# Will this change to a Trainium2 kernel pass its check?

The kernel runs 3 model parts in a row (gemma, jetmoe, whisper) on the 8 cores of one Trainium2 chip. It is written with Tile and Bass and kept as a source tree under src/, which a build step joins into one file. The check builds it, runs it in the instruction-level simulator with the race detector on, and compares the outputs with a reference. The source before the change passes.

## The change

~~~diff
--- a/src/common/exchange.py
+++ b/src/common/exchange.py
@@ -73,15 +73,16 @@
         every = [piece for parity in range(2) for _, pieces in moves(parity) for piece in pieces]
         self._sent(lane, 16, [src for _, src in every])
         self.cc.wait_inc(arrived, 16, acquire=[dst for dst, _ in every])
-    def to_root(self, parts):
+    def to_root(self, parts, everyone=False):
         arrivals = [self._begin(False)[0] for _ in parts]
         for core in arms(self.tc, [POOL]):
             for arrived, (slot, src, landing) in zip(arrivals, parts):
-                if core.rank:
+                if core.rank or everyone:
                     how = dict(dma_engine_mask=core.engines_to(0), **core.target(0))
                     self.cc.remote_dma(slot(core.rank), src, remote_sem=arrived, local_sem=None, **how)
-                else:
-                    self.cc.wait_inc(arrived, increments_to_root(), acquire=landing)
+            for arrived, (slot, src, landing) in zip(arrivals, parts):
+                if not core.rank:
+                    self.cc.wait_inc(arrived, increments_to_root(everyone), acquire=landing)
         self._sent()
     def _settle_oldest(self):
         lane = self.unread[0][0]
--- a/src/common/ring.py
+++ b/src/common/ring.py
@@ -10,9 +10,9 @@
         self.fed, self.freed, self.issued = sems.ring("fed", n), sems.get("freed"), sems.get("issued")
         self.n, self.pieces, self.slots = n, list(pieces), {}
         self.used = {}
-    def feed(self, name, numbers):
+    def feed(self, name, numbers, after=None):
         sync = self.nc.sync
-        with section(self.tc, name) as done:
+        with section(self.tc, name, after) as done:
             done(self.issued, 1, *(self.slots[slot] for slot in sorted({i % self.n for i in numbers})))
             sync.sem_inc(self.issued, 1)
             for i in numbers:
--- a/src/common/topology.py
+++ b/src/common/topology.py
@@ -24,11 +24,11 @@
     for arm in tc.SwitchCoreId(engines, n=ARMS):
         yield Core(arm)
 @cache
-def increments_to_root():
+def increments_to_root(everyone):
     sums = {}
     for i in range(ARMS):
         core = Core(ArmIdentity(i, n=ARMS))
-        if core.rank:
+        if core.rank or everyone:
             chip = (core.arm.node_id_4, core.arm.logical // N_CORES)
             sums[chip] = sums.get(chip, 0) + core.engines_to(0).bit_count()
     (total,) = set(sums.values())
--- a/src/gemma/down.py
+++ b/src/gemma/down.py
@@ -24,7 +24,7 @@
     k.ex_out.scatter_blocks(k.got[t][:], part[:])
 def finish(k, t):
     nc, r, got, pair = k.nc, k.r[t], k.got[t], k.pair
-    combine(nc, got[:, 0:4, :], got[:, 0:4, :], got[:, 4:8, :], ALU.add)
+    k.arrived = combine(nc, got[:, 0:4, :], got[:, 0:4, :], got[:, 4:8, :], ALU.add)
     combine(nc, pair[:], got[:, 0:2, :], got[:, 2:4, :], ALU.add)
     combine(nc, k.y2[:], pair[:, 0, :], pair[:, 1, :], ALU.add)
     nc.vector.tensor_tensor_reduce(
--- a/src/jetmoe/body.py
+++ b/src/jetmoe/body.py
@@ -36,21 +36,23 @@
         "squares:0 transpose:0 gather:0 take:0",
         "squares:1 transpose:1 gather:1 take:1 norms:0:2 preload:silu products:0",
         "activate:0 products:1 activate:1",
-        "squares:2 transpose:2 gather:2 take:2 norms:2:3 products:2 activate:2",
+        "squares:2 transpose:2 gather:2 take:2 norms:2:3 turn:0 turn:1 products:2 activate:2 turn:2",
     )
     play(k, order[step], STAGES)
+    if step == TB - 1:
+        k.hidden = shared_gather_send(k, slice(0, step * P))
 def last_tile(k):
     take_tile(k, TB - 1)
     play(k, f"norms:{TB - 1}:{TB} prepare_scales scales gathered:{ND - 1}:{ND}", STAGES)
+def connect_hidden(k):
+    k.hidden_tiles()
+    k.ex_hidden = open_exchange(k, [k.hs_all], 4, 0, "b", patient=False)
 def connect(k, following):
     k.received_tiles(following)
-    remote = [k.hs_all, k.s_recv, *k.y_recv, k.following]
+    remote = [k.s_recv, *k.y_recv, k.following]
     k.ex = open_exchange(k, remote, SENDS, 7, "a", patient=False)
 def shared_expert(k):
-    order = f"""
-        products:3 turn:0 gathered:0:4 turn:1 load_slots gathered:4:8 turn:2 gathered:8:{BLOCKS_BEFORE}
-    """
-    play(k, order, STAGES)
+    play(k, f"products:3 gathered:0:4 load_slots gathered:4:{BLOCKS_BEFORE}", STAGES)
 def gate_section(k, p):
     nc = k.nc
     with section(k.tc, "gate") as done:
@@ -100,11 +102,11 @@
 def routed_expert(k):
     p = k.p
     gate_section(k, p)
-    hidden = shared_gather_send(k)
+    k.hidden += shared_gather_send(k, slice((TB - 1) * P, TB * P))
     load_window_starts(k)
     up_start_section(k, p)
-    for arrival in hidden:
-        k.ex.arrive(arrival)
+    for arrival in k.hidden:
+        k.ex_hidden.arrive(arrival)
     up_section(k, p)
     k.free("hs_all")
 def overflow_check(k):
--- a/src/jetmoe/combine.py
+++ b/src/jetmoe/combine.py
@@ -24,21 +24,22 @@
         pairs = [(k.weigh[:, u, :], k.y_recv[i][:, u, cols]) for u in range(2)]
         accumulate(k.nc, ob, pairs, start=False, skip_group_check=True)
     for cols, ob, which in sum_places(k, g):
-        take(k.nc, which, k.near[i][0:OWN, 0, cols], ob)
+        take(k.nc, which, k.own[i][:, cols], ob)
 def collect(k):
-    def part(i, near, far):
+    def part(i, own, near, far):
         def slot(rank):
             if rank < IN_SBUF[i]:
                 return near[ts(rank % 2, OWN), rank // 2, :]
             return far[ts(rank - IN_SBUF[i], OWN), :]
-        return slot, near[0:OWN, 0, :], [near[:]] + ([far[:, :]] if far is not None else [])
+        return slot, own[:], [near[:]] + ([far[:, :]] if far is not None else [])
     look_back(k.nc, k.following, on=POOL)
-    k.ex_root.to_root([part(i, *both) for i, both in enumerate(zip(k.near, k.far))])
+    k.ex_root.to_root([part(i, *three) for i, three in enumerate(zip(k.own, k.near, k.far))], everyone=True)
+    k.free("own")
 def hand_on(k, i):
     cols, width = batch_columns(i), k.following.shape[1]
     if cols.start < width:
         n = min(cols.stop, width) - cols.start
-        hand_over(k.ex, k.following, k.near[i][0:OWN:TB, 0, 0:n], slice(cols.start, cols.start + n))
+        hand_over(k.ex, k.following, k.own[i][0:OWN:TB, 0:n], slice(cols.start, cols.start + n))
 def store(k):
     for core in arms(k.tc, [SP]):
         for i, (near, far) in enumerate(zip(k.near, k.far)) if core.rank == 0 else ():
--- a/src/jetmoe/config.py
+++ b/src/jetmoe/config.py
@@ -32,7 +32,7 @@
 SEND_BEHIND = 2 * N_PIECES + COMPLETE[0] + 1
 FSJ = FSL // 16
 DSL = D // N_CORES
-SENDS = 3 + len(BATCHES) + 2
+SENDS = 1 + len(BATCHES) + 2
 def batch_columns(i):
     first, (last, n) = GROUPS[BATCHES[i][0]][0], GROUPS[BATCHES[i][-1]]
     return slice(first * P, (last + n) * P)
--- a/src/jetmoe/layer.py
+++ b/src/jetmoe/layer.py
@@ -25,21 +25,22 @@
         self.squares = []
         self.sg_s = self.small("sg_s", [P, FSL], F32)
         self.hs = [self.tile(region, f"hs{b}", [P, FSL]) for b, region in enumerate(("small", "small", "more"))]
+    def hidden_tiles(self):
+        self.hsT, self.hs_all = self.tile("hsT", "hsT", [P, 2, T]), self.tile("hs_all", "hs_all", [P, FSJ, T])
     def received_tiles(self, following):
         self.free("gates")
         self.following = self.tile("next", "next_x", following)
         tile = self.tile
-        self.hs_all = tile("hs_all", "hs_all", [P, FSJ, T])
         self.s_recv = tile("s_recv", "s_recv", [OWN, D])
         self.y_recv = [tile("y_recv", f"y_recv{i}", [P, 2, batch_width(i)]) for i in range(len(BATCHES))]
-        self.hsT = tile("hsT", "hsT", [P, 2, T])
         self.hs_last = tile("last", "hs_last", [P, FSL])
         self.sg_last = tile("last", "sg_last", [P, FSL], F32)
         self.s_send = tile("s_send", "s_send", [P, TB, DSL])
     def finished_tiles(self):
-        self.near, self.far = [], []
+        self.own, self.near, self.far = [], [], []
         for i, in_sbuf in enumerate(IN_SBUF):
             n, rows = batch_width(i), T - in_sbuf * OWN
+            self.own.append(self.tile("own", f"own{i}", [OWN, n]))
             self.near.append(self.tile("near", f"near{i}", [P, in_sbuf // 2, n]))
             self.far.append(self.nc.dram_tensor(f"far{i}", [rows, n], BF16) if rows else None)
         self.finished = [*self.near, *(far[:, :] for far in self.far if far is not None)]
--- a/src/jetmoe/overflow.py
+++ b/src/jetmoe/overflow.py
@@ -115,8 +115,8 @@
 def replace_rows(k, total):
     for here, there in owned(k, total):
         k.nc.sync.dma_start(out=here, in_=there)
-    for i, near in enumerate(k.near):
-        k.nc.vector.tensor_copy(near[0:OWN, 0, :], k.dense_own[:, batch_columns(i)])
+    for i, own in enumerate(k.own):
+        k.nc.vector.tensor_copy(own[:], k.dense_own[:, batch_columns(i)])
     x = k.tile("dense", "dense_next", k.following.shape, F32)
     k.nc.sync.dma_start(out=x[:], in_=total[0 : x.shape[0], 0 : x.shape[1]])
     k.nc.vector.tensor_copy(k.following[:], x[:])
--- a/src/jetmoe/plan.py
+++ b/src/jetmoe/plan.py
@@ -15,6 +15,7 @@
     s_recv=area("H2", 0, 4096),
     y_recv=area("A B", 0, 8192),
     near=area("E", 0, 8704),
+    own=area("H2", 19520, 4096),
     sg=area("H2", 4736, 14784),
     hid=area("D1", 0, 7392),
     yw=area("D1", 7392, 8192),
--- a/src/jetmoe/shared.py
+++ b/src/jetmoe/shared.py
@@ -38,14 +38,14 @@
     copy = take(nc, ACT, k.hsT[0:FSB, 1, ts(b, P)], tb[0:FSB, P : 2 * P])
     if p is not None:
         copy.then_inc(p.tile3, 1)
-def shared_gather_send(k):
+def shared_gather_send(k, tokens):
     nj = P // 16
     return [
-        k.ex.everyone(
-            k.hs_all[:, js, :], src, "R (j i) f -> S (R i) j f", sizes={"j": js.stop - js.start}, tracked=False,
+        k.ex_hidden.everyone(
+            k.hs_all[:, js, tokens], src, "R (j i) f -> S (R i) j f", sizes={"j": js.stop - js.start}, tracked=False,
             later=True,
         )
-        for src, js in ((k.hsT[:, 0, :], slice(0, nj)), (k.hsT[0:FSB, 1, :], slice(nj, FSJ)))
+        for src, js in ((k.hsT[:, 0, tokens], slice(0, nj)), (k.hsT[0:FSB, 1, tokens], slice(nj, FSJ)))
     ]
 def shared_down_place(k):
     return k.bank[N_BANKS - 1][:, 512 - DSL : 512]
--- a/src/schedule.py
+++ b/src/schedule.py
@@ -30,9 +30,8 @@
         gemma_body.output(gemma, beside_output(gemma, moe, routing))
         jetmoe_body.last_tile(moe)
         store_rows(gemma, NT - 1)
-        feed(moe, (3, 11))
         gemma.ex_out.settle()
-        gemma.free("late", "rows", "sums", "pair", "got", "parts", "x1_own")
+        gemma.free("late", "rows", "sums", "pair", "parts", "x1_own")
         jetmoe_body.connect(moe, [P, TEXT_WIDTH])
         jetmoe_body.shared_expert(moe)
         moe.free("ws")
@@ -48,9 +47,9 @@
         moe.map.let_go()
         moe.free(*(region for region in moe.map.regions if region not in ("near", "next")))
         whisper_body.token_path(text, lambda: collect(moe), lambda: store_moe(moe))
-def feed(moe, slots, pieces=None):
+def feed(moe, slots, pieces=None, after=None):
     moe.slots(*slots)
-    moe.ring.feed(f"ring{slots[0]}", pieces or slots)
+    moe.ring.feed(f"ring{slots[0]}", pieces or slots, after)
 def beside_units(moe, routing):
     def between(n):
         if n == NT:
@@ -77,6 +76,10 @@
             moe.x_own = gemma.own
             moe.input_tiles()
             gemma.spare = spare_columns(moe)
+        elif t == NT + 1:
+            gemma.free("got")
+            feed(moe, (3, 11), after=gemma.arrived)
+            jetmoe_body.connect_hidden(moe)
         elif t == NT + 2:
             store_rows(gemma, 2)
         if t >= NT - 1:
--- a/src/whisper/loads.py
+++ b/src/whisper/loads.py
@@ -33,7 +33,6 @@
     k.w_cv = [tile("w_cv", f"w_cv{n}", [P, 5, 320]) for n in range(2)]
     k.mem += [tile("memT", "mem3", [P, D])] + [tile("frames_last", f"mem{f}", [P, D]) for f in (4, 5)]
     k.w_oO = tile("frames_last", "w_oO", [P, N_CORES, CW])
-    k.w_cq = tile("w_cq", "w_cq", [P, NK, CW])
     memr = tiles_of(ins["mem"][:, :])
     wck, wcv = runs(ins["w_ck"][:, :]), runs(ins["w_cv"][:, :])
     wo = ins["w_o"][:, :].rearrange("(i r) c -> r i c", r=320)
@@ -47,11 +46,13 @@
     w_o += [load(k.w_oC, mid, k.w_oC[:].rearrange("p q c -> p (q c)"))]
     k.stream.section("ld_whisper", [mem(0), *halves(k.w_ck, wck), mem(1), *qkv])
     k.next_loads = [*w_o, mem(2), mem(3)]
-    k.middle_loads = [[mem(4), load(k.w_cq, runs(ins["w_cq"][:, :])), mem(5)], halves(k.w_cv, wcv)]
+    k.middle_loads = [[mem(4), mem(5)], halves(k.w_cv, wcv)]
 def next_loads(k):
     k.stream.section("ld_whisper2", k.next_loads, after=k.mark["x"], in_flight=lambda i: IN_FLIGHT)
 def late_weights(k):
     ins = k.ins
+    k.w_cq = k.tile("w_cq", "w_cq", [P, NK, CW])
+    k.middle_loads[0].insert(1, load(k.w_cq, runs(ins["w_cq"][:, :])))
     k.w_coO = k.tile("w_out", "w_coO", [P, N_CORES, CW])
     k.w_coC = k.tile("w_out", "w_coC", [64, 4, CW])
     wco = ins["w_co"][:, :].rearrange("(i r) c -> r i c", r=320)
~~~

## Review

The diff adds a region own at H2 offset 19520, moves hs_all and hsT to an earlier moment in connect_hidden, and moves the w_cq tile later. The plan hunk names src/jetmoe/plan.py, so this look asks which areas H2, hs_all, hsT, got and w_cq occupy and which other regions lie on those bytes.

~~~text
$ cat -n src/jetmoe/plan.py | sed -n '1,80p'
1	from src.common.arena import SLOT, area
2	from src.common.hw import ACT, DVE
3	REGIONS = dict(
4	    gates=area("A", 4416, 160),
5	    small=area("H1", 0, 2 * SLOT),
6	    ws=area("D2", 4608, 11264),
7	    hT=area("D0", 4768 + SLOT, 5376),
8	    last=area("C", 2 * SLOT, 1056),
9	    more=area("H2", 4096, 640),
10	    xT=area("D1", 0, 16384),
11	    hsT=area("D1", 16384, 2048),
12	    s_send=area("D2", 2 * SLOT, 2048),
13	    hs_all=area("F", 0, 11264),
14	    next=area("F", 11264, 2560),
15	    s_recv=area("H2", 0, 4096),
16	    y_recv=area("A B", 0, 8192),
17	    near=area("E", 0, 8704),
18	    sg=area("H2", 4736, 14784),
19	    hid=area("D1", 0, 7392),
20	    yw=area("D1", 7392, 8192),
21	    y_send=area("F G", 13920, 8192),
22	    slot0=area("H1", 2 * SLOT, SLOT),
23	    slot1=area("C", 0, SLOT),
24	    slot2=area("C", SLOT, SLOT),
25	    slot3=area("D0", 4768, SLOT),
26	    slot4=area("D3", 0, SLOT),
27	    slot5=area("D3", SLOT, SLOT),
28	    slot6=area("H0", 0, SLOT),
29	    slot7=area("H0", SLOT, SLOT),
30	    slot8=area("H0", 2 * SLOT, SLOT),
31	    slot9=area("D2", 0, SLOT),
32	    slot10=area("D2", SLOT, SLOT),
33	    slot11=area("E", 0, SLOT),
34	    dense=area("C"),
35	    dense_w=area("H1", 2 * SLOT, SLOT),
36	)
37	BANKS = dict(route=6, weigh=7)
38	DOWN_BANKS = ((0, 3), (3, 3), (6, 3), (9, 3), (12, 2), (14, 2))
39	CUT_BANKS = ({DVE: 0, ACT: 1}, {DVE: 2, ACT: 3}, {DVE: 4}, {ACT: 5})
40	TURN_BANKS = ((6, 7), (6, 7), (0, 1), (4, 5))
41	SUM_BANKS = ({DVE: 2, ACT: 3}, {DVE: 6, ACT: 7}, {DVE: 0}, {ACT: 1})
~~~

The plan shows hs_all at F offset 0, hsT at D1 offset 16384, near and slot11 both at E offset 0, and sg ending at 4736+14784=19520 in H2, where the diff puts own. It does not show got or w_cq. This look asks which areas the other plans declare and how large each area is.

~~~text
$ grep -rnE 'area\(|SLOT|AREAS|[A-H][0-9]?=[0-9(]' src
src/jetmoe/plan.py:1:from src.common.arena import SLOT, area
src/jetmoe/plan.py:4:    gates=area("A", 4416, 160),
src/jetmoe/plan.py:5:    small=area("H1", 0, 2 * SLOT),
src/jetmoe/plan.py:6:    ws=area("D2", 4608, 11264),
src/jetmoe/plan.py:7:    hT=area("D0", 4768 + SLOT, 5376),
src/jetmoe/plan.py:8:    last=area("C", 2 * SLOT, 1056),
src/jetmoe/plan.py:9:    more=area("H2", 4096, 640),
src/jetmoe/plan.py:10:    xT=area("D1", 0, 16384),
src/jetmoe/plan.py:11:    hsT=area("D1", 16384, 2048),
src/jetmoe/plan.py:12:    s_send=area("D2", 2 * SLOT, 2048),
src/jetmoe/plan.py:13:    hs_all=area("F", 0, 11264),
src/jetmoe/plan.py:14:    next=area("F", 11264, 2560),
src/jetmoe/plan.py:15:    s_recv=area("H2", 0, 4096),
src/jetmoe/plan.py:16:    y_recv=area("A B", 0, 8192),
src/jetmoe/plan.py:17:    near=area("E", 0, 8704),
src/jetmoe/plan.py:18:    sg=area("H2", 4736, 14784),
src/jetmoe/plan.py:19:    hid=area("D1", 0, 7392),
src/jetmoe/plan.py:20:    yw=area("D1", 7392, 8192),
src/jetmoe/plan.py:21:    y_send=area("F G", 13920, 8192),
src/jetmoe/plan.py:22:    slot0=area("H1", 2 * SLOT, SLOT),
src/jetmoe/plan.py:23:    slot1=area("C", 0, SLOT),
src/jetmoe/plan.py:24:    slot2=area("C", SLOT, SLOT),
src/jetmoe/plan.py:25:    slot3=area("D0", 4768, SLOT),
src/jetmoe/plan.py:26:    slot4=area("D3", 0, SLOT),
src/jetmoe/plan.py:27:    slot5=area("D3", SLOT, SLOT),
src/jetmoe/plan.py:28:    slot6=area("H0", 0, SLOT),
src/jetmoe/plan.py:29:    slot7=area("H0", SLOT, SLOT),
src/jetmoe/plan.py:30:    slot8=area("H0", 2 * SLOT, SLOT),
src/jetmoe/plan.py:31:    slot9=area("D2", 0, SLOT),
src/jetmoe/plan.py:32:    slot10=area("D2", SLOT, SLOT),
src/jetmoe/plan.py:33:    slot11=area("E", 0, SLOT),
src/jetmoe/plan.py:34:    dense=area("C"),
src/jetmoe/plan.py:35:    dense_w=area("H1", 2 * SLOT, SLOT),
src/whisper/plan.py:1:from src.common.arena import SLOT, area
src/whisper/plan.py:3:    frames=area("D3"),
src/whisper/plan.py:4:    memT=area("H0"),
src/whisper/plan.py:5:    w_cv=area("D2", SLOT, 6400),
src/whisper/plan.py:6:    frames_last=area("D0", 4768, SLOT),
src/whisper/plan.py:7:    w_v=area("D2", 0, SLOT),
src/whisper/plan.py:8:    vectors=area("F", 0, 11264),
(99 lines in all)
~~~

The list stopped at 40 of 99 lines, so the area sizes and the place of got are not shown; it does show vectors in src/whisper/plan.py at F 0, which is where hs_all lies. This look asks what src/common/arena.py, named by line 1 of the plan, gives for the sizes and for the check of shared bytes.

~~~text
$ cat -n src/common/arena.py | sed -n '1,80p'
1	from math import prod
2	from src.common.hw import BANK, BF16, BYTES, F32
3	SBUF_BYTES = 212832
4	GRAIN = 32
5	SLOT = 8192
6	AREAS = dict(
7	    constants=2080,
8	    A=4576,
9	    B=3840,
10	    C=17984,
11	    D0=18432,
12	    D1=18432,
13	    D2=18432,
14	    D3=18432,
15	    E=9216,
16	    F=18432,
17	    G=9216,
18	    H0=24576,
19	    H1=24576,
20	    H2=24576,
21	)
22	def area(names, at=0, size=None):
23	    order, names = list(AREAS), names.split()
24	    first = order.index(names[0])
25	    assert order[first : first + len(names)] == names, names
26	    whole = sum(AREAS[name] for name in names)
27	    size = whole - at if size is None else size
28	    assert at + size <= whole, (names, at, size)
29	    return sum(AREAS[name] for name in order[:first]) + at, size
30	assert sum(AREAS.values()) <= SBUF_BYTES
31	class Arena:
32	    def __init__(self, sbuf, psum):
33	        self.sbuf, self.psum = sbuf, psum
34	        self.live = []
35	        self.held = {}
36	        self.banks = 0
37	    def place(self, owner, lo, hi, name, shape, dtype):
38	        for a, b, other, tile in self.live:
39	            assert hi <= a or b <= lo, f"{owner} {name} [{lo}, {hi}) would land on {other} {tile} [{a}, {b})"
40	        self.live.append((lo, hi, owner, name))
41	        return self.sbuf.tile(list(shape), dtype, name=f"{owner[0]}_{name}", offset=lo)
42	    def release(self, owner):
43	        self.live = [one for one in self.live if one[2] != owner]
44	    def bank(self, bank, shape, dtype, name):
45	        n = -(-prod(shape[1:]) * BYTES[dtype] // BANK)
46	        taken = self.held.keys() & set(range(bank, bank + n))
47	        assert not taken, f"{name} on banks {taken}, which {self.held} hold"
48	        self.banks += 1
49	        return self.psum.tile(list(shape), dtype, name=f"{name}_{self.banks}", offset=bank * BANK)
50	class Map:
51	    def __init__(self, arena, layer, regions, banks=()):
52	        self.arena, self.layer, self.regions, self.banks = arena, layer, regions, dict(banks)
53	        self.used = dict.fromkeys(regions, 0)
54	    def tile(self, region, name, shape, dtype=BF16):
55	        (base, size), at = self.regions[region], self.used[region]
56	        n = (prod(shape[1:]) * BYTES[dtype] + GRAIN - 1) // GRAIN * GRAIN
57	        assert at + n <= size, f"{self.layer} {region} is full at {name}: {at} + {n} > {size}"
58	        self.used[region] = at + n
59	        return self.arena.place((self.layer, region), base + at, base + at + n, name, shape, dtype)
60	    def free(self, *regions):
61	        for region in regions:
62	            self.used[region] = 0
63	            self.arena.release((self.layer, region))
64	    def close(self):
65	        self.free(*self.regions)
66	        self.let_go()
67	    def hold(self, banks, shape, dtype=F32):
68	        tiles = [self.arena.bank(bank, shape, dtype, f"{self.layer}_held") for bank in banks]
69	        self.arena.held |= dict.fromkeys(banks, self.layer)
70	        return tiles
71	    def let_go(self, *banks):
72	        for bank in banks or [bank for bank, layer in self.arena.held.items() if layer == self.layer]:
73	            del self.arena.held[bank]
74	    def bank(self, use, shape, dtype=F32, turn=0):
75	        banks = self.banks[use] if isinstance(use, str) else use
76	        bank = banks if isinstance(banks, int) else banks[turn % len(banks)]
77	        return self.arena.bank(bank, shape, dtype, f"{self.layer}_{use if isinstance(use, str) else 'bank'}")
~~~

The earlier list named vectors at F offset 0 in src/whisper/plan.py, and frames_last at D0 4768, which is the place of slot3. This look asks where w_cq, w_out and the other Whisper regions lie and thus which of them meet the moved tiles.

~~~text
$ cat -n src/whisper/plan.py | sed -n '1,50p'
1	from src.common.arena import SLOT, area
2	REGIONS = dict(
3	    frames=area("D3"),
4	    memT=area("H0"),
5	    w_cv=area("D2", SLOT, 6400),
6	    frames_last=area("D0", 4768, SLOT),
7	    w_v=area("D2", 0, SLOT),
8	    vectors=area("F", 0, 11264),
9	    w_cq=area("H2", 19520, 3200),
10	    w_out=area("H1"),
11	    w_down=area("C", 0, 12800),
12	    probs=area("D1"),
13	    far=area("F G", 13920, 13728),
14	    near=area("A B", 0, 6528),
15	    tokens=area("H2", 0, 19520),
16	    x1=area("C", 12800, 5184),
17	    x2=area("D0", 4768 + SLOT, 5472),
18	)
19	BANKS = dict(
20	    lnA=5, hT=7, hT_act=5, b_qkv=2, x_columns=3, qk=6, v=7, qkT=5, qkcT=7, scores=(6, 5, 7), pT=6, mix=5,
21	    x_new=(5, 6), gram=7,
22	    memT=(0, 1), cq_rows=0, cq_spread=5, cq=7, cqT=7, cqcT=5,
23	    cross_scores=(0, 3), cross_pT=(0, 1, 3, 4), norm=0, cross_mix=(2, 5),
24	    up_rows=4, up=(0, 1, 2, 3, 4), down=(7, 5, 0), token_row=6, x_rows=7, reduced=4,
25	)
26	KV_BANKS = ([2, 3, 4], [6, 7])
~~~

The arena asserts on live overlaps at build time; own spans H2 19520 to 23616 and w_cq H2 19520 to 22720, so they share bytes and own must be dead before the w_cq load. This look asks how to_root tracks the source of each send and what _sent and arrive wait for.

~~~text
$ cat -n src/common/exchange.py | sed -n '1,80p'
1	from concourse.kernels.custom_comms import collective
2	from src.common.hw import ALL, ALU, N_CORES, POOL
3	from src.common.topology import arms, increments_to_root
4	RING = 34
5	def open_exchange(k, outs, sends, lanes, stream, patient=True):
6	    program = k.program
7	    n = sends + lanes if program.exchanges else RING
8	    assert sends + lanes <= RING
9	    program.exchanges += 1
10	    block = k.tc.collective(replica_groups=ALL, shared_outs=[o[:] for o in outs], sems=n, stream=stream)
11	    return Exchange(k.tc, block, n - sends - lanes, sends, patient)
12	class Exchange:
13	    def __init__(self, tc, block, spare, sends, patient):
14	        self.tc, self.block, self.patient = tc, block, patient
15	        self.cc = block.__enter__()
16	        slots = list(self.cc.sems)[spare:]
17	        self.arrivals, self.lanes = slots[:sends], slots[sends:]
18	        self.unread = []
19	    def _begin(self, tracked):
20	        lane = None
21	        if tracked:
22	            lane = self.lanes.pop(0)
23	            self.lanes.append(lane)
24	            while self.patient and any(u[0] is lane for u in self.unread):
25	                self._settle_oldest()
26	        return self.arrivals.pop(0), lane
27	    def _sent(self, lane=None, count=0, srcs=()):
28	        if lane is not None:
29	            self.unread.append((lane, count, list(srcs)))
30	        if self.block is not None:
31	            self.block.__exit__(None, None, None)
32	            self.block = None
33	    def meet(self, *outs):
34	        self.cc.wait_entry_barrier(synchronizes=[o[:] for o in outs])
35	        self._sent()
36	    def everyone(self, dst, src, repeat=None, tracked=True, later=False, **pattern):
37	        arrived, lane = self._begin(tracked)
38	        if repeat is not None:
39	            pattern["repeat"] = repeat
40	        inc = self.cc.remote_dma_broadcast_einops(dst, src, remote_sem=arrived, local_sem=lane, **pattern)
41	        self._sent(lane, self.tc.nc.gpsimd.remote_dma_broadcast_local_sem_inc, [src])
42	        if later:
43	            return arrived, inc, dst
44	        self.arrive((arrived, inc, dst))
45	    def gather(self, dst, src):
46	        self.everyone(dst, src, _pattern("R p -> S p R", src))
47	    def gather_rows(self, dst, src):
48	        self.everyone(dst, src, _pattern("R p -> S (R p)", src))
49	    def gather_in_turn(self, dst, src):
50	        self.everyone(dst, src, _pattern("R i -> S (i R)", src))
51	    def scatter(self, dst, src, **how):
52	        return self.everyone(dst, src, rearrange=_pattern("R (S i) -> S i R", src), **how)
53	    def scatter_rows(self, dst, src, **how):
54	        sizes = dict(i=src.shape[0] // N_CORES)
55	        return self.everyone(dst, src, rearrange=_pattern("R (S i) -> S (R i)", src), sizes=sizes, **how)
56	    def scatter_blocks(self, dst, src, **how):
57	        i, blocks = src.shape[0] // N_CORES, src.rearrange("p (c f) -> p c f", c=N_CORES)
58	        return self.everyone(dst, blocks, rearrange="R (S i) c f -> S (c i) R f", sizes=dict(i=i), **how)
59	    def arrive(self, arrival):
60	        slot, inc, dst = arrival
61	        self.cc.wait_inc(slot, inc, acquire=[dst])
62	    def pair(self, moves):
63	        arrived, lane = self._begin(True)
64	        share = 16 // len(moves(0))
65	        for core in arms(self.tc, [POOL]):
66	            self.cc.remote_dma_fused(
67	                [
68	                    core.transfer(core.rank ^ flip, range(n * share, (n + 1) * share), pieces, arrived)
69	                    for n, (flip, pieces) in enumerate(moves(core.rank % 2))
70	                ],
71	                local_sem=lane,
72	            )
73	        every = [piece for parity in range(2) for _, pieces in moves(parity) for piece in pieces]
74	        self._sent(lane, 16, [src for _, src in every])
75	        self.cc.wait_inc(arrived, 16, acquire=[dst for dst, _ in every])
76	    def to_root(self, parts):
77	        arrivals = [self._begin(False)[0] for _ in parts]
78	        for core in arms(self.tc, [POOL]):
79	            for arrived, (slot, src, landing) in zip(arrivals, parts):
80	                if core.rank:
~~~

The exchange lines show local_sem empty for untracked sends, and the diff shows it empty for to_root, with arrivals popped one per send from the block semaphores. They do not show what protects the source. The schedule hunks free got and call connect_hidden, and the hunk of src/jetmoe/combine.py frees own, so this look asks in which order gemma, moe and whisper steps place and free these tiles.

~~~text
$ cat -n src/schedule.py | sed -n '1,80p'
1	from src.common.hw import P, POOL
2	from src.common.order import run
3	from src.gemma import body as gemma_body
4	from src.gemma.config import NT
5	from src.gemma.down import keep_own, store as store_rows
6	from src.gemma.layer import Gemma
7	from src.jetmoe import body as jetmoe_body
8	from src.jetmoe.combine import collect, store as store_moe
9	from src.jetmoe.config import D as MOE_WIDTH, TB
10	from src.jetmoe.dispatch import spare_columns
11	from src.jetmoe.layer import Jetmoe
12	from src.jetmoe.loads import load_gates, load_shared, load_shared_down
13	from src.jetmoe.route import route
14	from src.whisper import body as whisper_body
15	from src.whisper.config import D as TEXT_WIDTH, T as TEXT_TOKENS
16	from src.whisper.layer import Whisper
17	def schedule(program):
18	    with program.tc.manual_schedule():
19	        gemma = Gemma(program, program.outs[0])
20	        gemma_body.prologue(gemma)
21	        gemma_body.attention(gemma)
22	        moe = Jetmoe(program, program.outs[1], gemma.own_rows)
23	        gemma_body.projection_and_norm(gemma)
24	        gemma_body.first_units(gemma)
25	        load_gates(moe)
26	        load_shared(moe)
27	        feed(moe, range(4, 9))
28	        routing = route(moe)
29	        gemma_body.other_units(gemma, beside_units(moe, routing))
30	        gemma_body.output(gemma, beside_output(gemma, moe, routing))
31	        jetmoe_body.last_tile(moe)
32	        store_rows(gemma, NT - 1)
33	        feed(moe, (3, 11))
34	        gemma.ex_out.settle()
35	        gemma.free("late", "rows", "sums", "pair", "got", "parts", "x1_own")
36	        jetmoe_body.connect(moe, [P, TEXT_WIDTH])
37	        jetmoe_body.shared_expert(moe)
38	        moe.free("ws")
39	        feed(moe, (9, 10), [i for i in range(9, len(moe.ring.pieces)) if i != 11])
40	        gemma.free("next")
41	        moe.routed_tiles()
42	        keep_own(gemma)
43	    jetmoe_body.routed_expert(moe)
44	    text = Whisper(program, program.outs[2], moe.following[0:TEXT_TOKENS, :])
45	    with program.tc.manual_schedule():
46	        jetmoe_body.down_and_sums(moe, lambda: whisper_body.first_stages(text))
47	        gemma.map.close()
48	        moe.map.let_go()
49	        moe.free(*(region for region in moe.map.regions if region not in ("near", "next")))
50	        whisper_body.token_path(text, lambda: collect(moe), lambda: store_moe(moe))
51	def feed(moe, slots, pieces=None):
52	    moe.slots(*slots)
53	    moe.ring.feed(f"ring{slots[0]}", pieces or slots)
54	def beside_units(moe, routing):
55	    def between(n):
56	        if n == NT:
57	            moe.program.rank(POOL)
58	        elif n == 2 * NT:
59	            feed(moe, (0,))
60	            load_shared_down(moe)
61	        elif n > 2 * NT:
62	            run(routing, 1)
63	    return between
64	def beside_output(gemma, moe, routing):
65	    def between(t):
66	        if t == 0:
67	            feed(moe, (1, 2))
68	            run(routing, 1)
69	        elif t == 1:
70	            run(routing)
71	        elif t == 2:
72	            store_rows(gemma, 0)
73	        elif t == NT - 1:
74	            store_rows(gemma, 1)
75	            gemma.own_tile()
76	            moe.x = [tile[:, 0:MOE_WIDTH] for tile in gemma.next]
77	            moe.x_own = gemma.own
78	            moe.input_tiles()
79	            gemma.spare = spare_columns(moe)
80	        elif t == NT + 2:
~~~

The down.py hunk makes finish keep the result of its first combine as the order for the early feed. This look asks which tile got[t] each step of src/gemma/down.py reads last and what sends land in got.

~~~text
$ cat -n src/gemma/down.py | sed -n '1,60p'
1	from src.common.exchange import hand_over_blocks
2	from src.common.hw import ACT, ALU, DVE, P, SP, ts
3	from src.common.norms import power
4	from src.common.order import run
5	from src.common.products import accumulate, combine, product, scaled_sum, take
6	from src.common.topology import arms
7	from src.common.vectors import one_plus
8	from src.gemma.config import CHUNKS, COLS, D, EPS, FC, NT, OWN
9	TAKES = (DVE, ACT, DVE, ACT, ACT)
10	def send_x1(k):
11	    k.ex_out.scatter_rows(k.x1_own[:], k.x1[:])
12	def make_gain(k):
13	    k.g_m2 = one_plus(k, "late", "g_m2", k.g_m2_raw[:], [P, COLS])
14	def down(k, t, beside):
15	    part = k.parts[t % 2]
16	    if t >= 2:
17	        k.ex_out.release(part)
18	    for c, (lo, hi) in enumerate(CHUNKS):
19	        y = k.psum("y2", [P, hi - lo], turn=len(CHUNKS) * t + c)
20	        accumulate(k.nc, y[:], [(k.hid[t, n // 3][:, n % 3, :], k.w_down[n][:, lo:hi]) for n in range(FC // P)])
21	        take(k.nc, TAKES[c], part[:, lo:hi], y[:])
22	        for end in beside.get(c, ()):
23	            run(end, 1)
24	    k.ex_out.scatter_blocks(k.got[t][:], part[:])
25	def finish(k, t):
26	    nc, r, got, pair = k.nc, k.r[t], k.got[t], k.pair
27	    combine(nc, got[:, 0:4, :], got[:, 0:4, :], got[:, 4:8, :], ALU.add)
28	    combine(nc, pair[:], got[:, 0:2, :], got[:, 2:4, :], ALU.add)
29	    combine(nc, k.y2[:], pair[:, 0, :], pair[:, 1, :], ALU.add)
30	    nc.vector.tensor_tensor_reduce(
31	        out=k.rows_out[t][:], in0=k.y2[:], in1=k.y2[:], scale=1.0 / D, scalar=0.0, op0=ALU.mult, op1=ALU.add,
32	        accum_out=r[:, 8:9],
33	    )
34	    combine(nc, k.y2[:], k.y2[:], k.g_m2[:], ALU.mult)
35	    yield
36	    if k.spare is None:
37	        ps, how = k.psum("sum_y2", [P, 1])[:], {}
38	    else:
39	        ps, how = k.spare[:, t : t + 1], dict(start=False, skip_group_check=True)
40	    product(nc, ps, k.same[:].rearrange("p c i -> p (c i)"), r[:, 8:9], **how)
41	    nc.vector.tensor_scalar_add(r[:, 4:5], ps, EPS)
42	    power(nc, r[:, 5:6], r[:, 4:5], k.c.minus_half[:])
43	    scaled_sum(nc, k.rows_out[t][:], k.y2[:], r[:, 5:6], k.x1_own[:, t, :])
44	    hand_over_blocks(k.ex_out, k.next[t][:], k.rows_out[t][:])
45	    k.stream.store((k.own_rows[ts(t, P), :], k.rows_out[t][:]))
46	def store(k, t):
47	    for core in arms(k.tc, [SP]):
48	        if core.rank == 0:
49	            k.stream.store((k.out[ts(t, P), :], k.next[t][:]))
50	def keep_own(k):
51	    k.nc.vector.memset(k.own[:], 0.0)
52	    for t in range(NT):
53	        rows = k.own[32 * t : 32 * t + OWN, :].rearrange("i (c f) -> i c f", f=COLS)
54	        k.stream.store((rows, k.own_rows[ts(t, P), :].rearrange("(c i) f -> i c f", i=OWN)))
~~~

Where k.spare is set, finish writes a sum into its column t with start=False, and line 79 of src/schedule.py sets k.spare from spare_columns, which comes from src/jetmoe/dispatch.py. Turns 0 to 2 now run earlier. This look asks in which bank the spare columns lie and what fills it.

~~~text
$ cat -n src/jetmoe/dispatch.py | sed -n '1,60p'
1	from src.common.hw import ACT, ALU, BF16, DVE, F32, P, ts
2	from src.common.norms import power, square_sum
3	from src.common.products import accumulate, take, take_blocks, transpose_all
4	from src.common.ring import Sums, spans
5	from src.common.sync import no_wait
6	from src.common.vectors import feature_blocks, split_high_low
7	from src.jetmoe.config import CAP, D, EPS, ND, PER_BANK, STRIDE, TB
8	def sum_squares(k, b):
9	    junk = k.hT[:].rearrange("p j s -> p (j s)")[:, 0:D]
10	    k.squares.append(square_sum(k.nc, k.x[b], k.ssq[:, b : b + 1], junk))
11	def norm_scales(k, first, end):
12	    tiles = slice(first, end)
13	    k.nc.vector.tensor_scalar(
14	        out=k.ssq[:, tiles], in0=k.ssq[:, tiles], scalar1=1.0 / D, scalar2=EPS, op0=ALU.mult, op1=ALU.add
15	    )
16	    power(k.nc, k.rstd[:, tiles], k.ssq[:, tiles], k.c.minus_half[:].to_broadcast([P, end - first]))
17	def half_bank(k, h):
18	    return k.bank[(0, 7)[h]][:].bitcast(BF16).rearrange("p (j t) -> p j t", j=ND // 2)
19	def transpose_tile(k, b):
20	    x = feature_blocks(k.x[b], ND)
21	    transpose_all(k.nc, k.c.ident[:], [(half_bank(k, j // 8)[:, j % 8, :], x[:, j, :]) for j in range(ND)])
22	def evacuate_tile(k, b, *act):
23	    for h in range(2):
24	        js, which = ts(h, ND // 2), ACT if h in act else DVE
25	        take_blocks(k.nc, which, k.xT[:, js, ts(b, P)], half_bank(k, h), k.gT[:, js], wide=which == DVE)
26	def gathered(k):
27	    return Sums(k.bank[1:], spans(ND + 2, PER_BANK), CAP, STRIDE)
28	def spare_columns(k):
29	    return gathered(k)[ND + 1]
30	def gather_tile(k, b):
31	    sums, x = gathered(k), feature_blocks(k.x[b], ND)
32	    for j in range(ND):
33	        k.nc.tensor.matmul(
34	            sums[j], x[:, j, :], k.pick[:, b, :],
35	            start=b == 0 and sums.opens(j), stop=b == TB - 1, skip_group_check=True,
36	        )
37	def slot_scales_prepare(k):
38	    terms = [k.small(name, [P, TB]) for name in ("rs_hi", "rs_lo")]
39	    split_high_low(k.nc, [term[:] for term in terms], k.rstd[:])
40	    k.rs_wide = k.small("rs_wide", [P, 2, TB, P])
41	    for n, term in enumerate(terms):
42	        take(k.nc, DVE, k.rs_wide[:, n], term[:].rearrange("p (b o) -> p b o", o=1).to_broadcast([P, TB, P]))
43	def slot_scales(k):
44	    out = gathered(k)[ND + 1]
45	    accumulate(k.nc, out, [(k.rs_wide[:, n // TB, n % TB, :], k.pick[:, n % TB, :]) for n in range(2 * TB)])
46	    k.slot_rstd = k.small("slot_rstd", [P, CAP], F32)
47	    take(k.nc, DVE, k.slot_rstd[:], out)
48	def evacuate_gathered(k, js, signal=None):
49	    for j in js:
50	        done = k.nc.vector.scalar_tensor_tensor(
51	            k.hT[:, j, :], gathered(k)[j], k.gT[:, j : j + 1], k.slot_rstd[:], ALU.mult, ALU.mult
52	        )
53	        if signal is not None:
54	            done.then_inc(signal, 1)
55	            continue
56	        for square in k.squares:
57	            no_wait(k.tc, done, square, "the slots' scales come from the squares already")
~~~

The schedule lines show line 49 freeing the regions of moe other than near and next, and the diff leaves own out of that exemption. The turn stage comes from src/jetmoe/shared.py in the diff. This look asks which banks turn takes, how it takes them, and what it reads and writes.

~~~text
$ cat -n src/jetmoe/shared.py | sed -n '1,60p'
1	from src.common.hw import ACT, AF, ALU, BF16, N_BANKS, N_CORES, P, ts
2	from src.common.products import accumulate, take, transpose_all
3	from src.jetmoe.config import DSL, FSA, FSB, FSJ, FSL, ND, STRIDE, TB
4	def shared_bank(k, b):
5	    return k.bank[(0, 7)[b % 2]]
6	def shared_products(k, b):
7	    out = shared_bank(k, b)[:, 0 : 2 * FSL].rearrange("p (n f) -> p n f", n=2)
8	    accumulate(k.nc, out, [(k.xT[:, j, ts(b, P)], k.ws[:, :, j, :]) for j in range(ND)])
9	def shared_activate(k, b, p=None):
10	    nc, bank = k.nc, shared_bank(k, b)
11	    rs = k.rstd[:, b : b + 1]
12	    def by_block(ap):
13	        return ap.rearrange("p (i j) -> p j i", j=FSJ)
14	    sg, hs = (k.sg_s, k.hs[b]) if p is None else (k.sg_last, k.hs_last)
15	    act = nc.scalar.activation(sg[:], bank[:, 0:FSL], AF.Silu, scale=rs)
16	    if p is not None:
17	        act.then_inc(p.tile3, 1)
18	        nc.vector.wait_ge(p.tile3, 1)
19	    mult = nc.vector.scalar_tensor_tensor(
20	        hs[:].rearrange("p (j i) -> p j i", j=FSJ), by_block(bank[:, FSL : 2 * FSL]), rs, by_block(sg[:]),
21	        ALU.mult, ALU.mult,
22	    )
23	    if p is not None:
24	        mult.then_inc(p.tile3, 1)
25	def turned_place(k):
26	    return k.bank[6][:].bitcast(BF16)[:, 2 * (STRIDE + 2) : 2 * (STRIDE + 2) + 2 * P]
27	def shared_turn(k, b, p=None):
28	    nc, tb, hs = k.nc, turned_place(k), k.hs[b] if p is None else k.hs_last
29	    if p is not None:
30	        nc.tensor.wait_ge(p.tile3, 2)
31	    turn = transpose_all(
32	        nc, k.c.ident[:], [(tb[:, 0:P], hs[:, 0:FSA]), (tb[0:FSB, P : 2 * P], hs[:, FSA:FSL])]
33	    )
34	    if p is not None:
35	        turn.then_inc(p.tile3, 1)
36	        nc.scalar.wait_ge(p.tile3, 3)
37	    take(nc, ACT, k.hsT[:, 0, ts(b, P)], tb[:, 0:P])
38	    copy = take(nc, ACT, k.hsT[0:FSB, 1, ts(b, P)], tb[0:FSB, P : 2 * P])
39	    if p is not None:
40	        copy.then_inc(p.tile3, 1)
41	def shared_gather_send(k):
42	    nj = P // 16
43	    return [
44	        k.ex.everyone(
45	            k.hs_all[:, js, :], src, "R (j i) f -> S (R i) j f", sizes={"j": js.stop - js.start}, tracked=False,
46	            later=True,
47	        )
48	        for src, js in ((k.hsT[:, 0, :], slice(0, nj)), (k.hsT[0:FSB, 1, :], slice(nj, FSJ)))
49	    ]
50	def shared_down_place(k):
51	    return k.bank[N_BANKS - 1][:, 512 - DSL : 512]
52	def shared_down_products(k, p, b):
53	    for j in range(FSJ):
54	        mm = k.nc.tensor.matmul(
55	            shared_down_place(k), k.hs_all[:, j, ts(b, P)], k.wsd[:, j, :],
56	            start=False, stop=j == FSJ - 1, skip_group_check=True,
57	        )
58	        p(mm, *[p.summed] * (j == FSJ - 1))
59	def take_shared_rows(k, p):
60	    nc = k.nc
~~~

Line 26 of shared.py places each turn in bank 6, and line 27 of dispatch.py builds gathered from k.bank[1:], accumulating from tile 0 to tile TB-1. The turns of tiles 0 to 2 now precede gather:3. Does transpose_all set start, and how do Sums and spans assign places, opens included?

~~~text
$ grep -rnE 'start|class Sums|opens|spans|stride|per_bank|divmod|transpose' src/common
src/common/sync.py:22:            start_after(tc, inner, after)
src/common/sync.py:24:def start_after(tc, instruction, earlier, reason="(no reason given)"):
src/common/products.py:3:def accumulate(nc, out, pairs, start=True, stop=True, **how):
src/common/products.py:6:        last = nc.tensor.matmul(out, lhsT, rhs, start=start and n == 0, stop=stop and n == len(pairs) - 1, **how)
src/common/products.py:10:def transpose_all(nc, ident, moves):
src/common/products.py:12:        last = nc.tensor.transpose(dst, src, ident)
src/common/products.py:46:    transpose_all(k.nc, k.c.ident[0:rows, 0:rows], [(ps[:, j, :], src) for j, src in enumerate(srcs)])
src/common/products.py:54:        k.nc.tensor.matmul(out, k.c.zeros[:, 0:P], k.c.zero_columns(2 * ZEROS), start=True, stop=True)
src/common/stream.py:3:from src.common.sync import section, start_after
src/common/stream.py:30:                    sync.dma_start(out=dst, in_=src).then_inc(at[0], 16)
src/common/stream.py:33:            start = self.nc.sync.dma_start(out=dst, in_=src)
src/common/stream.py:35:                start_after(self.tc, start.ins, after, "keep bulk loads out of the exchange's way")
src/common/stream.py:38:            self.nc.scalar.dma_start(out=dst, in_=src)
src/common/stream.py:41:            engine(self.nc, which).dma_start(out=dst, in_=src)
src/common/ring.py:22:                sync.dma_start(out=self._place(i, shape), in_=src).then_inc(self.fed[i % self.n], 16)
src/common/ring.py:38:class Sums:
src/common/ring.py:39:    def __init__(self, banks, spans, width, stride):
src/common/ring.py:40:        self.banks, self.spans, self.width, self.stride = banks, spans, width, stride
src/common/ring.py:42:        return next((b, n - first) for b, (first, count) in enumerate(self.spans) if first <= n < first + count)
src/common/ring.py:43:    def opens(self, n):
src/common/ring.py:47:        return place == self.spans[b][1] - 1
src/common/ring.py:50:        return self.banks[b][:, place * self.stride : place * self.stride + self.width]
src/common/ring.py:52:        columns = self.banks[b][:, 0 : self.spans[b][1] * self.stride]
src/common/ring.py:53:        return columns.rearrange("p (a s) -> p a s", s=self.stride)[:, :, 0 : self.width]
src/common/ring.py:54:def spans(count, per_bank):
src/common/ring.py:55:    return [(first, min(per_bank, count - first)) for first in range(0, count, per_bank)]
src/common/program.py:20:        self.ins = {key[len(name) + 1 :]: value for key, value in program.ins.items() if key.startswith(name + "_")}
~~~

The transpose at line 12 of products.py passes no start of its own; spans gives consecutive sums, and opens is not fully shown, though line 47 belongs to another query. The matter is whether a transpose in bank 6 between gather:2 and gather:3 loses the pending sum there. What do the docs say about start within a bank?

~~~text
$ grep -rnE 'start=|[Ss]tart flag|pending.?zero|zero region|skip_group_check|is_transpose|nc\.tensor\.transpose|start_tensor' docs
(library or docs, not printed)
~~~

Lines 14 and 129 of docs/trainium-docs/memories/02-psum.md say that on TRN2 a start=True matmul clears the written bits of its bank in the quadrants that it writes, and that the next start=False matmul onto bytes there which it left unwritten overwrites them; line 139 may cover transposes. How many sums does PER_BANK put in bank 6, and does late_weights, which places w_cq, stand before or after collect, which reads own?

~~~text
$ grep -rnE 'PER_BANK.*=|STRIDE.*=|^ND\b|^D, |^D =|, ND\b.*=|CAP.*= |late_weights|collect\(|middle_loads|def token_path|[^a-z]turned_place|half_bank|play\(|"turn"|turn=' src
src/jetmoe/dispatch.py:17:def half_bank(k, h):
src/jetmoe/dispatch.py:21:    transpose_all(k.nc, k.c.ident[:], [(half_bank(k, j // 8)[:, j % 8, :], x[:, j, :]) for j in range(ND)])
src/jetmoe/dispatch.py:25:        take_blocks(k.nc, which, k.xT[:, js, ts(b, P)], half_bank(k, h), k.gT[:, js], wide=which == DVE)
src/jetmoe/body.py:30:    products=shared_products, activate=shared_activate, turn=shared_turn, load_slots=load_slots_in_use,
src/jetmoe/body.py:33:    play(k, f"squares:{b} transpose:{b} gather:{b} take:{b}{':1' * (b == TB - 1)}", STAGES)
src/jetmoe/body.py:41:    play(k, order[step], STAGES)
src/jetmoe/body.py:44:    play(k, f"norms:{TB - 1}:{TB} prepare_scales scales gathered:{ND - 1}:{ND}", STAGES)
src/jetmoe/body.py:53:    play(k, order, STAGES)
src/jetmoe/body.py:60:        evacuate_gathered(k, range(BLOCKS_BEFORE, ND - 1), signal=p.blocks)
src/jetmoe/config.py:4:D = 2048
src/jetmoe/config.py:5:ND = D // P
src/jetmoe/config.py:15:CAP = 168
src/jetmoe/config.py:17:STRIDE = 170
src/jetmoe/config.py:18:PER_BANK = 3
src/jetmoe/overflow.py:56:        h=tile("h", [P, D])[:], w=[tile(f"w{m}", [P, ND, P], region="dense_w") for m in range(2)],
src/jetmoe/shared.py:25:def turned_place(k):
src/jetmoe/shared.py:28:    nc, tb, hs = k.nc, turned_place(k), k.hs[b] if p is None else k.hs_last
src/jetmoe/routed.py:41:    freed_by_act = {(0, PER_BANK * b): lambda b=b: wait(p.gated, b + 1) for b in range(N_BANKS)}
src/jetmoe/combine.py:28:def collect(k):
src/whisper/cross_attn.py:11:    s = k.psum("cross_scores", [120, 3, 512], turn=j)
src/whisper/cross_attn.py:54:        k.oT, k.oC = k.psum("cross_mix", [P, T]), k.psum("cross_mix", [64, TC], turn=1)
src/whisper/body.py:14:from src.whisper.loads import first_loads, first_vectors, late_weights, next_loads, small_loads
src/whisper/body.py:24:    play(k, order, STAGES, background=k.bg)
src/whisper/body.py:31:    k.stream.behind(k.middle_loads[n], k.bg.last)
src/whisper/body.py:36:    swap_c=swap_c, project=project_qkv, take_v=evacuate_v, turn=self_transposes, turn_c=self_transposes_c,
src/whisper/body.py:121:def token_path(k, collect, store):
src/whisper/body.py:125:    collect()
src/whisper/body.py:127:    k.late = late_weights(k)
src/whisper/config.py:3:D = 1280
src/whisper/mlp.py:20:    ups = [k.psum("up", [P, T], turn=m) for m in range(NM)]
src/whisper/mlp.py:21:    dn = [k.psum("down", [P, hi - lo, T], turn=b) for b, (lo, hi) in enumerate(PARTS)]
src/whisper/columns.py:25:    yps = [k.psum("x_new", [80, T], turn=m) for m in range(2)]
src/whisper/self_attn.py:57:        k.s_ps = [k.psum("scores", [T, T], turn=n) for n in range(2)]
src/whisper/self_attn.py:60:        k.s_ps.append(k.psum("scores", [T, T], turn=2))
src/whisper/loads.py:50:    k.middle_loads = [[mem(4), load(k.w_cq, runs(ins["w_cq"][:, :])), mem(5)], halves(k.w_cv, wcv)]
src/whisper/loads.py:53:def late_weights(k):
src/schedule.py:50:        whisper_body.token_path(text, lambda: collect(moe), lambda: store_moe(moe))
src/gemma/down.py:19:        y = k.psum("y2", [P, hi - lo], turn=len(CHUNKS) * t + c)
src/gemma/body.py:48:    play(k, "x:0 stats:0 warm:4:4 xx:1 stats:1 scale:0", STAGES)
src/gemma/body.py:57:    play(k, order, STAGES, steps)
(56 lines in all)
~~~

The last look shows PER_BANK 3, STRIDE 170, D 2048, and token_path calling collect at line 125 before late_weights at line 127, so own is read before w_cq is placed. Bank 6 therefore holds sums 15, 16 and 17. The run is to show whether turns 0 to 2, placed before gather:3, lose the partial sum 15.

## Verdict

1. The change moves turn:0, turn:1 and turn:2 from shared_expert into the step of tile 2, ahead of last_tile with gather:3.
2. Sums: config.py gives PER_BANK 3 and STRIDE 170. dispatch.py:27 starts at bank 1, so with 3 sums to a bank the sixth bank, bank 6, begins at sum 5*3=15. Sum 15 is block ND-1 (2048/128-1, with P likely 128).
3. gather_tile accumulates sum 15 over tiles 0 to 3; start needs b == 0, so gather:3 must add.
4. shared.py:26 puts the turns in bank 6 from float column 172, inside the place of sum 16 (170 to 337). The bytes of sum 15 (0 to 167) are not overwritten.
5. Formerly last_tile finished gather:3 and evacuated gathered:15 before the first turn. Nothing keeps that order now.
6. 02-psum.md:14 and 129: on TRN2 a start=True matmul clears the written bits of its bank in the quadrants that it writes, and the next start=False matmul onto bytes there which it left unwritten overwrites them. By line 139, likely, each turn clears them too. gather:3 then overwrites sum 15, losing tiles 0 to 2, and routed outputs go wrong.
7. own and w_cq share H2 bytes from 19520, but whisper/body.py:125 and 127 put collect first. The wait for the sends' source reads was not read: open.
8. Also open: got against slots 3 and 11, hs_all in F, stream b semaphores, the time middle_loads is issued. Bank 6 weighs most.

Forecast: wrong values.

## The check

~~~text
tile_stack_gemma_jetmoe_whisper_b.py: 50 modules, 3161 lines
Relative error of output 0 in the simulator: 8.000e-03
Relative error of output 1 in the simulator: 7.321e-02
Relative error of output 2 in the simulator: 9.621e-02
E   AssertionError: relative error 7.321042e-02 > 2e-2 in output 1
E   assert 0.07321042216498563 < 0.02
1 failed
~~~

## Finding the cause

The check shows output 1 off by 7.3e-02, with no error from the race detector or a read check, which fits a partial sum lost in bank 6. This look asks, around the hunk of src/jetmoe/body.py, how the stages of tile 2 and tile 3 follow each other and which other sections use the banks.

~~~text
$ cat -n src/jetmoe/body.py | sed -n '22,82p'
22	)
23	def preload(k, function):
24	    k.nc.scalar.preload_act_table(dict(silu=AF.Silu)[function])
25	def gathered_blocks(k, first, end):
26	    evacuate_gathered(k, range(first, end))
27	STAGES = dict(
28	    preload=preload, squares=sum_squares, transpose=transpose_tile, gather=gather_tile, take=evacuate_tile,
29	    norms=norm_scales, prepare_scales=slot_scales_prepare, scales=slot_scales, gathered=gathered_blocks,
30	    products=shared_products, activate=shared_activate, turn=shared_turn, load_slots=load_slots_in_use,
31	)
32	def take_tile(k, b):
33	    play(k, f"squares:{b} transpose:{b} gather:{b} take:{b}{':1' * (b == TB - 1)}", STAGES)
34	def early_tiles(k, step):
35	    order = (
36	        "squares:0 transpose:0 gather:0 take:0",
37	        "squares:1 transpose:1 gather:1 take:1 norms:0:2 preload:silu products:0",
38	        "activate:0 products:1 activate:1",
39	        "squares:2 transpose:2 gather:2 take:2 norms:2:3 turn:0 turn:1 products:2 activate:2 turn:2",
40	    )
41	    play(k, order[step], STAGES)
42	    if step == TB - 1:
43	        k.hidden = shared_gather_send(k, slice(0, step * P))
44	def last_tile(k):
45	    take_tile(k, TB - 1)
46	    play(k, f"norms:{TB - 1}:{TB} prepare_scales scales gathered:{ND - 1}:{ND}", STAGES)
47	def connect_hidden(k):
48	    k.hidden_tiles()
49	    k.ex_hidden = open_exchange(k, [k.hs_all], 4, 0, "b", patient=False)
50	def connect(k, following):
51	    k.received_tiles(following)
52	    remote = [k.s_recv, *k.y_recv, k.following]
53	    k.ex = open_exchange(k, remote, SENDS, 7, "a", patient=False)
54	def shared_expert(k):
55	    play(k, f"products:3 gathered:0:4 load_slots gathered:4:{BLOCKS_BEFORE}", STAGES)
56	def gate_section(k, p):
57	    nc = k.nc
58	    with section(k.tc, "gate") as done:
59	        k.shape_reg = nc.tensor.shape_register(0)
60	        nc.tensor.move_shape([k.shape_reg], [[(1, k.n_slots)]])
61	        shared_activate(k, TB - 1, p)
62	        evacuate_gathered(k, range(BLOCKS_BEFORE, ND - 1), signal=p.blocks)
63	        gate_projection(k, p)
64	        activate_gate(k, p)
65	        used = [k.hsT, k.hs_last, k.sg_last, k.rstd, k.c.ident, k.sg, k.hT, k.gT, k.slot_rstd, *k.bank]
66	        done(p.tile3, 4, *used, *k.ring.read())
67	def up_start_section(k, p):
68	    with section(k.tc, "up_start") as done:
69	        p.up = Projection(k, p, 1)
70	        up_projection_start(k, p)
71	        done(p.started, 1, k.hT, *k.bank, *k.ring.read())
72	def up_section(k, p):
73	    with section(k.tc, "up") as done:
74	        up_projection_rest(k, p)
75	        take_shared_rows(k, p)
76	        multiply_up(k, p)
77	        done(p.sent, TB, k.s_send, k.hs_all, k.wsd)
78	        done(p.summed, TB, k.hid, k.c.zeros, *k.bank, *k.ring.read())
79	        done(p.upped, N_BANKS, k.sg, k.hT)
80	def down_section(k, p):
81	    with section(k.tc, "down") as done:
82	        for i, groups in enumerate(BATCHES):
~~~

Line 39 runs the three turns between gather:2 and the gather:3 of line 45, and bank 0 or 7 carries products. This look asks for each use of k.bank, hold and bank numbers in src/jetmoe, to learn which bank is free of open sums at the turns of tiles 0 to 2.

~~~text
$ grep -rnE 'bank\[|\.bank\b|hold\(|_bank\(|let_go|turned_place|shared_down_place|spare' src/jetmoe
src/jetmoe/dispatch.py:17:def half_bank(k, h):
src/jetmoe/dispatch.py:18:    return k.bank[(0, 7)[h]][:].bitcast(BF16).rearrange("p (j t) -> p j t", j=ND // 2)
src/jetmoe/dispatch.py:21:    transpose_all(k.nc, k.c.ident[:], [(half_bank(k, j // 8)[:, j % 8, :], x[:, j, :]) for j in range(ND)])
src/jetmoe/dispatch.py:25:        take_blocks(k.nc, which, k.xT[:, js, ts(b, P)], half_bank(k, h), k.gT[:, js], wide=which == DVE)
src/jetmoe/dispatch.py:27:    return Sums(k.bank[1:], spans(ND + 2, PER_BANK), CAP, STRIDE)
src/jetmoe/dispatch.py:28:def spare_columns(k):
src/jetmoe/down.py:9:    return Sums(k.bank, DOWN_BANKS, CAP, STRIDE)
src/jetmoe/down.py:47:        tb = k.bank[b][:].bitcast(BF16)
src/jetmoe/down.py:56:    src, dst = k.bank[TURN_BANKS[g][u]][:].bitcast(BF16)[:, 0 : n * P], k.y_send[i][:, u, at : at + n * P]
src/jetmoe/body.py:65:        used = [k.hsT, k.hs_last, k.sg_last, k.rstd, k.c.ident, k.sg, k.hT, k.gT, k.slot_rstd, *k.bank]
src/jetmoe/body.py:71:        done(p.started, 1, k.hT, *k.bank, *k.ring.read())
src/jetmoe/body.py:78:        done(p.summed, TB, k.hid, k.c.zeros, *k.bank, *k.ring.read())
src/jetmoe/body.py:84:        done(p.rows[N_GROUPS - 1], 2, k.yw, k.c.ident, k.hid, *k.bank)
src/jetmoe/layer.py:23:        self.bank = self.map.hold(range(N_BANKS), [P, 512])
src/jetmoe/overflow.py:77:        tb = k.bank[j % 2][:].bitcast(BF16)[:, 0:P]
src/jetmoe/overflow.py:86:        ps = k.bank[2 * m + 2][:, 0:P]
src/jetmoe/overflow.py:96:    ps = k.bank[6][:, 0:CHUNK]
src/jetmoe/overflow.py:110:        ps = k.bank[c][0:OWN, :]
src/jetmoe/shared.py:4:def shared_bank(k, b):
src/jetmoe/shared.py:5:    return k.bank[(0, 7)[b % 2]]
src/jetmoe/shared.py:7:    out = shared_bank(k, b)[:, 0 : 2 * FSL].rearrange("p (n f) -> p n f", n=2)
src/jetmoe/shared.py:10:    nc, bank = k.nc, shared_bank(k, b)
src/jetmoe/shared.py:15:    act = nc.scalar.activation(sg[:], bank[:, 0:FSL], AF.Silu, scale=rs)
src/jetmoe/shared.py:20:        hs[:].rearrange("p (j i) -> p j i", j=FSJ), by_block(bank[:, FSL : 2 * FSL]), rs, by_block(sg[:]),
src/jetmoe/shared.py:25:def turned_place(k):
src/jetmoe/shared.py:26:    return k.bank[6][:].bitcast(BF16)[:, 2 * (STRIDE + 2) : 2 * (STRIDE + 2) + 2 * P]
src/jetmoe/shared.py:28:    nc, tb, hs = k.nc, turned_place(k), k.hs[b] if p is None else k.hs_last
src/jetmoe/shared.py:50:def shared_down_place(k):
src/jetmoe/shared.py:51:    return k.bank[N_BANKS - 1][:, 512 - DSL : 512]
src/jetmoe/shared.py:55:            shared_down_place(k), k.hs_all[:, j, ts(b, P)], k.wsd[:, j, :],
src/jetmoe/shared.py:63:        copy = take(nc, ACT, k.s_send[:, b, :], shared_down_place(k))
src/jetmoe/shared.py:67:            copy = nc.scalar.activation(shared_down_place(k), k.c.zero_columns(DSL), AF.Copy)
src/jetmoe/routed.py:29:    return Sums(k.bank, spans(NF, PER_BANK), CAP, STRIDE)
src/jetmoe/combine.py:13:        yield slice(at + n * width, at + (n + 1) * width), k.bank[b][0:OWN, 0:width], which
~~~

The list names bank 6 for gathered sums, the turns and overflow, and banks 0 and 7 for half_bank and the products, whose groups close before the next stage. Line 139 of 02-psum.md, pointed to earlier, may state what a transpose does to written bits. Does it apply to transposes?

~~~text
$ cat -n docs/trainium-docs/memories/02-psum.md | sed -n '124,162p'
(library or docs, not printed)
~~~

The previous lines concern the written bits. By dispatch.py:35 gather:3 passes no start, as b == 0 fails; which sum opens bank 6 at tile 0 depends on Sums.opens, of which only the def at line 43 of src/common/ring.py was shown. This look asks which sum of a bank opens it and whether sum 15 is the opener of bank 6.

~~~text
$ cat -n src/common/ring.py | sed -n '36,56p'
36	    def last_pieces(self):
37	        return [i for i in range(len(self.pieces)) if not self.has_later(i)]
38	class Sums:
39	    def __init__(self, banks, spans, width, stride):
40	        self.banks, self.spans, self.width, self.stride = banks, spans, width, stride
41	    def find(self, n):
42	        return next((b, n - first) for b, (first, count) in enumerate(self.spans) if first <= n < first + count)
43	    def opens(self, n):
44	        return self.find(n)[1] == 0
45	    def completes(self, n):
46	        b, place = self.find(n)
47	        return place == self.spans[b][1] - 1
48	    def __getitem__(self, n):
49	        b, place = self.find(n)
50	        return self.banks[b][:, place * self.stride : place * self.stride + self.width]
51	    def all_of(self, b):
52	        columns = self.banks[b][:, 0 : self.spans[b][1] * self.stride]
53	        return columns.rearrange("p (a s) -> p a s", s=self.stride)[:, :, 0 : self.width]
54	def spans(count, per_bank):
55	    return [(first, min(per_bank, count - first)) for first in range(0, count, per_bank)]
56	class Reader:
~~~

Line 139 of 02-psum.md says yes, on trn2, for elements of 1 or 2 bytes: at any start value the transpose clears the same written bits as a start=True would. Lines 43 and 44 of ring.py show that place 0, here sum 15, opens its bank, and with b == 0 only for the first tile. Does a place in bank 7 for the turns of tiles 0 to 2 bring the outputs back under 2e-2?

Output 1 is off by 7.321e-02 against the limit of 2e-2. Line 39 of src/jetmoe/body.py now runs turn:0, turn:1 and turn:2 between gather:2 and the gather:3 of last_tile. shared.py:26 puts each turn in bank 6, where gathered (dispatch.py:27, three sums to a bank) holds sums 15 to 17. On trn2 a bf16 transpose on the PE clears the written bits of its bank in the quadrants that it writes. gather_tile passes start only when b == 0, so the start=False products of gather:3 for sum 15 overwrite the sum of tiles 0 to 2 instead of adding to it. Formerly the turns followed gathered:15 in last_tile. The columns do not overlap, and no race or read check spoke. Output 2, at 9.621e-02, likely follows from output 1.

~~~diff
--- a/src/jetmoe/shared.py
+++ b/src/jetmoe/shared.py
@@ -22,10 +22,12 @@
     )
     if p is not None:
         mult.then_inc(p.tile3, 1)
-def turned_place(k):
+def turned_place(k, p):
+    if p is None:
+        return k.bank[7][:].bitcast(BF16)[:, 0 : 2 * P]
     return k.bank[6][:].bitcast(BF16)[:, 2 * (STRIDE + 2) : 2 * (STRIDE + 2) + 2 * P]
 def shared_turn(k, b, p=None):
-    nc, tb, hs = k.nc, turned_place(k), k.hs[b] if p is None else k.hs_last
+    nc, tb, hs = k.nc, turned_place(k, p), k.hs[b] if p is None else k.hs_last
     if p is not None:
         nc.tensor.wait_ge(p.tile3, 2)
     turn = transpose_all(
~~~

The check likely passes. Bank 7 has no open sum at the three turns: the transposes of tile 2 are taken before them, products:1 is closed and activated, and products:2 uses bank 0. The turn of tile 3 stays in bank 6, after sum 15 is taken.

~~~text
tile_stack_gemma_jetmoe_whisper_b.py: 50 modules, 3163 lines
Relative error of output 0 in the simulator: 8.000e-03
Relative error of output 1 in the simulator: 9.049e-03
Relative error of output 2 in the simulator: 1.021e-02
1 passed
~~~

The fix was run again with one part left out at a time (lines of the changed kernel):
- src/jetmoe/shared.py:25: needed; without it: E   TypeError: jetmoe_shared__turned_place() takes 1 positional argument but 2 were given
- src/jetmoe/shared.py:28: needed; without it: E   TypeError: jetmoe_shared__turned_place() missing 1 required positional argument: 'p'

## Why

In src/jetmoe/body.py the change put turn:0 to turn:2 between gather:2 and gather:3, while src/jetmoe/shared.py placed them in bank 6, which held the unfinished gathered sum 15. By 02-psum.md, on trn2, a PE transpose with elements one or two bytes wide clears, at any start value, the written bits of its bank in the quadrants it writes; a start=False matmul overwrites where the bit is clear. By that rule gather:3 replaced the sum of tiles 0 to 2. Output 1 erred by 7.321e-02; with only those three turns moved to bank 7, the check passed. That run isolates the turns' place, not the clearing of bits.

In these runs, bf16 turns in bank 6 failed between two gathers of sum 15, and held in bank 6 after that sum was taken, or in bank 7 with no sum open there.

Read before the verdict: src/jetmoe/plan.py:1-80, src/common/arena.py:1-80, src/whisper/plan.py:1-50, src/common/exchange.py:1-80, src/schedule.py:1-80, src/gemma/down.py:1-60, src/jetmoe/dispatch.py:1-60, src/jetmoe/shared.py:1-60.
